# Will this change to a Trainium2 kernel pass its check?

The kernel runs 3 model parts in a row (persimmon, moonl, qwen317) on the 8 cores of one Trainium2 chip. It is written with Tile and Bass and kept as a source tree under src/, which a build step joins into one file. The check builds it, runs it in the instruction-level simulator with the race detector on, and compares the outputs with a reference. The source before the change passes.

## The change

~~~diff
--- a/src/common/consts.py
+++ b/src/common/consts.py
@@ -3,7 +3,7 @@
 from src.common.types import ALU, BF, CORES, F32, MASKED, OWN, P
 ROWS = [("persimmon_g_a", 16), ("persimmon_b_a", 16)]
 LATER = [("moonl_g_a", 12)]
-BLOCKS = [("persimmon_g_m", 16), ("persimmon_b_m", 16), ("persimmon_b_up", 8), ("moonl_g_c", 3), ("moonl_g_m", 12), ("qwen317_g_a", 16)]
+BLOCKS = [("persimmon_g_m", 16), ("persimmon_b_m", 16), ("moonl_g_c", 3), ("moonl_g_m", 12), ("qwen317_g_a", 16)]
 DOWN = ("persimmon_b_down", 16)
 COLS = sum(n for _, n in ROWS + LATER + BLOCKS)
 class Consts:
@@ -12,6 +12,7 @@
         self.mask = ctx.tile("mask", [P, P], BF)
         self.ones = ctx.tile("ones", [P, P], BF)
         self.pick = ctx.tile("pick", [P, OWN], BF)
+        self.kind = ctx.tile("kind", [P, 32], F32)
         self.pick_i = ctx.tile("pick_i", [P, 6, 6 * OWN], BF)
         self.vec, self.at, n = ctx.tile("vec", [P, COLS], F32), {}, 0
         for name, count in ROWS + LATER + BLOCKS:
@@ -34,6 +35,9 @@
         g = ctx.nc.gpsimd
         g.memset(self.mask[:], 0.0)
         g.affine_select(self.mask[:], self.mask[:], pattern=[[-1, P]], compare_op=ALU.is_ge, fill=MASKED, base=0, channel_multiplier=1)
+        g.memset(self.kind[:], 0.0)
+        for n in range(4):
+            g.affine_select(self.kind[:], self.kind[:], pattern=[[-1, 32]], compare_op=ALU.not_equal, fill=1.0, base=-32 * n, channel_multiplier=1)
     def picks(self, ctx, behind):
         g = ctx.nc.gpsimd
         ops = [g.memset(self.pick[:], 0.0)]
@@ -54,7 +58,7 @@
     def later(self, ctx):
         nc, count = ctx.nc, sum(n for _, n in BLOCKS)
         nc.vector.tensor_copy(self.cols(*LATER[0]), self.raw[:])
-        turned = ctx.mem.bank("vecT", [P, count + DOWN[1]], BF, 7)
+        turned = ctx.mem.bank("vecT", [P, count + DOWN[1]], BF, 5)
         nc.tensor.transpose(turned[:], self.rows[:], self.ident[: count + DOWN[1], : count + DOWN[1]])
         nc.vector.tensor_copy(self.vec[:, COLS - count :], turned[:, :count])
         nc.vector.tensor_copy(self.b_down[:], turned[:, count:])
--- a/src/common/places.py
+++ b/src/common/places.py
@@ -9,6 +9,8 @@
     "source": _const(9248, 96), "vec_rows": _const(1632, 256), "vec_raw": _const(1888, 32), "vec_down": _const(1920, 64), "pick_i": _const(2848, 1152),
     "stats": (160 / 1024, *((2144 + 160 * i) / 1024 for i in range(4))),
     "rows": _const(4000, 4096),
+    "b_up_row": _const(4000, 2048), "gb": _const(6048, 1024), "products": (0.5, 7072 / 1024, 7584 / 1024), "kind": _const(1984, 128), "rank": _const(2112, 32),
+    "b_up_kinds": _const(16800, 64), "root_kinds": _const(16864, 32),
     "x_own": _const(8096, 4096),
     "q_raw": _const(8096, 1024), "q_raw_row": _const(9472, 1024), "own_row": _const(9120, 64), "head": _const(9184, 32), "head_block": _const(9216, 32),
     "table": _const(12192, 3072), "swing": _const(15264, 1536),
@@ -28,7 +30,8 @@
     "cs": (0.375, A + 46), "gain_swap": (0.125, A + 46.375), "gains": (0.25, A + 46.5), "gain_row": (0.25, A + 46.75),
     "shift": (1 / 32, A + 56.5 - 1 / 32), "minus_mean": (1 / 32, A + 46.75), "unit": (0.1875, A + 46.5), "shift_row": (0.75, W + 126.5),
     "sq2": (3, A + 51), "x1_hi": (3, A + 56.5), "x1_lo": (3, A + 32), "mean2": (0.375, A + 45), "root2": (0.375, A + 45.375),
-    "x1": (8, A + 24), "h2": (3, A + 36), "h2_all": (9, A, A + 3, A + 9, A + 15),
+    "rank_values": (0.375, A + 45.75), "rank_rounded": (0.1875, A + 46.125), "rank_all": (1.5, A + 36), "root_col": (1 / 32, A + 37.5, A + 37.5 + 1 / 32),
+    "x1": (8, A + 24), "h2": (3.1875, A + 24), "h2_all": (6, A, A + 6, A + 12, A + 18),
     "hid": (12, A + 39), "relu": (1.5, A + 51, A + 52.5, A + 54), "y0": (4, A + 51),
     "part": (6, A + 56, A + 32), "arrived": (6, *(A + 6 * a for a in range(4))),
 }
--- a/src/persimmon/attention.py
+++ b/src/persimmon/attention.py
@@ -3,7 +3,7 @@
 from src.common.arena import Banks
 from src.common.types import BF, CORES, ENGINES, F32, P
 from src.persimmon import config as c
-from src.persimmon import heads, ln1, oproj, qkv, start
+from src.persimmon import heads, ln1, ln2, oproj, qkv, start
 BEHIND, AHEAD = 2, 2
 def scores(ctx, plan, i, h, ring):
     nc, n = ctx.nc, 128 * (i + 1)
@@ -23,7 +23,7 @@
         for h, pT in heads:
             lo = 64 * (h % 2)
             ctx.nc.tensor.matmul(out[lo : lo + 64, :], plan.v[:, k, 64 * h : 64 * h + 64], pT[:, k, :], start=k == 0, stop=k == i)
-def run(ctx, plan, begin_next):
+def run(ctx, plan, late, begin_next):
     nc = ctx.nc
     plan.qT, plan.kT = ctx.tile("qT", [P, c.MY_HEADS, c.TOKENS], BF), ctx.tile("kT", [P, c.PAIRS, c.TOKENS], BF)
     nc.vector.memset(plan.qT[:], 0.0)
@@ -70,6 +70,9 @@
                     turns.dve_norm()
                 elif i == c.TILES - 3 and h == 0:
                     minus = oproj.shift(ctx, plan)
+                    late()
+                elif i == c.TILES - 3 and h == 1:
+                    ln2.kinds(ctx, plan)
                 softmax.exp(ctx, p[:, :n], s[:, :n], one)
                 if project:
                     if h == 2:
@@ -98,7 +101,7 @@
         for on in ("act", "dve"):
             turn_next(ps_t2, on)
             mix_next("dve")
-        for begin in begin_next:
+        for begin in [*begin_next, *ln2.products(ctx, plan, 7)]:
             begin()
         warm.pe(ctx, 2, plan.w_o[0][:, 0, :])
 
--- a/src/persimmon/down.py
+++ b/src/persimmon/down.py
@@ -24,7 +24,7 @@
     nc, n, cols = ctx.nc, c.MY_TOKENS, slice(512 * a, 512 * a + 512)
     y = ring.next([n, 512], F32)
     sums.groups(ctx, y, lambda i: plan.arrived[a][:, i, :], range(c.TILES), False)
-    nc.vector.tensor_tensor(plan.y[:, cols], y[:], plan.x1[:, cols], ALU.add)
+    nc.vector.scalar_tensor_tensor(plan.y[:, cols], y[:], plan.scale[:], plan.x1[:, cols], ALU.mult, ALU.add)
 def run(ctx, plan, done, after):
     plan.sent, plan.arrived = [], [ctx.tile("arrived", [P, c.TILES, 512], BF) for _ in range(CHUNKS)]
     plan.y = ctx.tile("y0", [c.MY_TOKENS, c.WIDTH], BF)
--- a/src/persimmon/ln2.py
+++ b/src/persimmon/ln2.py
@@ -1,19 +1,50 @@
-from src.common import evac, norms, warm
+from src.common import evac
 from src.common.arena import Banks
-from src.common.exchange import gather_chunks
-from src.common.types import ACT, ALU, BF, ENGINES, F32, P
+from src.common.exchange import Exchange
+from src.common.types import ACT, ALU, AX, BF, CORES, ENGINES, F32, P
 from src.persimmon import config as c
 from src.persimmon import oproj
 from src.persimmon.oproj import PARTS
-CHUNKS = (2, 4, 4, 6)
+CHUNK = 4
+RANK = 32
+FOURTH = c.MY_HIDDEN // 4
+def kinds(ctx, plan):
+    nc, kind = ctx.nc, ctx.const.kind
+    plan.rank = ctx.tile("rank", [P, 4], F32)
+    for n, (of, negate) in enumerate(((slice(0, 3), False), (slice(3, 6), True), (slice(1, 6, 3), True), (slice(2, 6, 3), True))):
+        nc.vector.tensor_reduce(plan.rank[:, n : n + 1], kind[:, of], axis=AX.X, op=ALU.add, negate=negate)
+    plan.gb = ctx.tile("gb", [P, c.KT, RANK], BF)
+    nc.vector.memset(plan.gb[:], 0.0)
+    for n, name in enumerate(("persimmon_b_m", "persimmon_g_m")):
+        nc.vector.tensor_copy(plan.gb[:, :, 3 * n : 3 * n + 3], ctx.const.cols(name, c.KT).unsqueeze(2).broadcast_to([P, c.KT, 3]))
+    plan.b_up_kinds, plan.root_kinds = ctx.tile("b_up_kinds", [1, RANK], BF), ctx.tile("root_kinds", [P, 1], BF)
+    nc.vector.memset(plan.b_up_kinds[:], 0.0)
+    nc.vector.memset(plan.b_up_kinds[:, 0:3], 1.0)
+    nc.vector.tensor_tensor(plan.root_kinds[:], kind[:, 0:1], kind[:, 1:2], ALU.add)
+def products(ctx, plan, bank):
+    nc, ps = ctx.nc, ctx.mem.bank("products", [P, FOURTH], F32, bank)
+    rows = lambda a: slice(RANK * a, RANK * a + RANK)
+    def blocks(lo, hi):
+        for k in range(lo, hi):
+            for a in range(4):
+                cols = slice(FOURTH * (a % 2), FOURTH * (a % 2) + FOURTH)
+                nc.tensor.matmul(ps[rows(a), :], plan.gb[:, k, :], plan.w_up[a // 2][:, k, cols], start=k == 0, stop=False)
+    def finish():
+        for a in range(4):
+            nc.tensor.matmul(ps[rows(a), :], plan.b_up_kinds[:], plan.b_up[:, FOURTH * a : FOURTH * a + FOURTH], start=False, stop=True)
+        rounded, plan.products = (ctx.tile("products", [P, FOURTH], BF) for _ in range(2))
+        nc.vector.tensor_copy(rounded[:], ps[:])
+        nc.vector.scalar_tensor_tensor(plan.products[:], rounded[:], plan.rank[:, 3:4], ps[:], ALU.mult, ALU.add)
+    return [lambda: blocks(0, c.KT), finish]
 def run(ctx, plan):
     nc, n, ps, last = ctx.nc, c.MY_TOKENS, plan.x1_ps, len(PARTS) - 1
-    own, sq, hi, lo = (ctx.tile(name, [P, c.KT, n], BF) for name in ("h2", "sq2", "x1_hi", "x1_lo"))
-    plan.x1_halves = hi, lo
+    own, sq, hi, lo = (ctx.tile(name, [P, count, n], BF) for name, count in (("h2", c.KT + 1), ("sq2", c.KT), ("x1_hi", c.KT), ("x1_lo", c.KT)))
+    plan.x1_halves, plan.ranks = (hi, lo), own[:, c.KT, :]
     mean, root = ctx.tile("mean2", [P, n], F32), ctx.tile("root2", [P, n], F32)
     sums = [ctx.mem.bank("sum2", [P, n], F32, bank) for bank in (4, 5)]
     part = lambda tile, b: tile[:, slice(*PARTS[b]), :]
-    wide = lambda row, count: row[:].unsqueeze(1).broadcast_to([P, count, n])
+    chunks = [(lo, lo + CHUNK, ctx.tile("h2_all", [P, CORES, CHUNK * n], BF)) for lo in range(0, c.KT, CHUNK)]
+    plan.ranks_all = ctx.tile("rank_all", [P, CORES, n], BF)
     def add_up(b):
         for total, values in zip(sums, (hi, sq)):
             for m in range(*PARTS[b]):
@@ -22,37 +53,43 @@
         for m in range(*PARTS[b]):
             nc.vector.scalar_tensor_tensor(lo[:, m, :], ps[b][:, m - PARTS[b][0], :], ctx.const.b_down[:, m : m + 1], hi[:, m, :],
                                            ALU.add, ALU.subtract)
-    def scale(first, last):
-        nc.vector.tensor_tensor(own[:, first:last, :], own[:, first:last, :], wide(root, last - first), ALU.mult)
-        for m in range(first, last):
-            evac.affine(ctx, own[:, m, :], own[:, m, :], ctx.const.col("persimmon_g_m", m), ctx.const.col("persimmon_b_m", m))
-    with ctx.tc.manual_schedule(engines=ENGINES):
+    with Exchange(ctx, [tile[:] for _, _, tile in chunks] + [plan.ranks_all[:]], "ln2") as ex, ctx.tc.manual_schedule(engines=ENGINES):
+        waiting = list(chunks)
         for b in range(len(PARTS)):
             oproj.bank(ctx, plan, b)
             nc.vector.tensor_copy(part(hi, b), ps[b][:])
+            for m in range(*PARTS[b]):
+                evac.copy(ctx, own[:, m, :], hi[:, m, :], ctx.const.col("persimmon_g_m", m), on="act" if m % 2 else "dve")
             nc.scalar.activation(part(sq, b), part(hi, b), ACT.Square)
             if b:
                 add_up(b - 1)
-            if b < last - 1:
+            if waiting[0][1] == PARTS[b][1]:
+                first, behind, tile = waiting.pop(0)
+                ex.gather(tile[:], own[:, first:behind, :].rearrange("p k t -> p (k t)"))
+            if b < last:
                 rest(b)
         add_up(last)
-        warm.pe(ctx, 18, plan.w_up[0][:, 0, :])
         nc.scalar.mul(mean[:], sums[0][:], 1.0 / c.WIDTH)
         nc.vector.tensor_tensor(root[:], mean[:], mean[:], ALU.mult)
         nc.vector.scalar_tensor_tensor(root[:], sums[1][:], 1.0 / c.WIDTH, root[:], ALU.mult, ALU.subtract)
-        norms.inverse_root(ctx, root[:], root[:], c.EPS)
-        done = 0
-        for b, (first, behind) in enumerate(PARTS):
-            nc.vector.tensor_tensor(part(own, b), ps[b][:], wide(mean, behind - first), ALU.subtract)
-            for end in (2, 6, 10, c.KT):
-                if done < end <= behind:
-                    scale(done, end)
-                    done = end
-        rest(last - 1)
+        nc.scalar.activation(root[:], root[:], ACT.Ln, bias=ctx.const.eps[c.EPS][:])
+        nc.scalar.activation(root[:], root[:], ACT.Exp, scale=0.5)
+        values, rounded = ctx.tile("rank_values", [P, n], F32), ctx.tile("rank_rounded", [P, n], BF)
+        nc.vector.tensor_scalar_mul(values[:], mean[:], plan.rank[:, 1:2])
+        nc.vector.scalar_tensor_tensor(values[:], root[:], plan.rank[:, 0:1], values[:], ALU.mult, ALU.add)
+        nc.vector.tensor_copy(rounded[:], values[:])
+        nc.vector.scalar_tensor_tensor(plan.ranks, rounded[:], plan.rank[:, 2:3], values[:], ALU.mult, ALU.add)
         rest(last)
-        plan.hg, plan.hg_arrived = gather_chunks(ctx, "ln2", "h2_all", own[:].rearrange("p k t -> p (k t)"), n, CHUNKS)
+        plan.hg_arrived = ex.gather(plan.ranks_all[:], plan.ranks)
+        plan.hg = chunks
 def residual(ctx, plan):
-    nc, n, ring = ctx.nc, c.MY_TOKENS, Banks(ctx, "x1", [6, 7, 4, 5])
+    nc, n, ring = ctx.nc, c.MY_TOKENS, Banks(ctx, "x1", [6, 4, 5, 7])
+    roots, plan.scale = ctx.mem.bank("root", [n, 1], F32, 7), ctx.tile("root_col", [n, 1], F32)
+    nc.tensor.matmul(roots[:], plan.ranks[0:RANK, :], plan.root_kinds[0:RANK, :], start=True, stop=True)
+    square = ctx.tile("root_col", [n, 1], F32)
+    nc.vector.tensor_copy(plan.scale[:], roots[:])
+    nc.vector.tensor_tensor(square[:], plan.scale[:], plan.scale[:], ALU.mult)
+    nc.vector.reciprocal(plan.scale[:], square[:])
     plan.x1 = ctx.tile("x1", [n, c.WIDTH], F32)
     for a in range(c.WIDTH // 512):
         rows = ring.next([n, 512], F32)
--- a/src/persimmon/loads.py
+++ b/src/persimmon/loads.py
@@ -32,6 +32,9 @@
     plan.b_qkv = ctx.tile("b_qkv", [1, 3, c.MY_COLS], BF)
     for n, name in enumerate("qkv"):
         small(ctx, plan.b_qkv[:, n, :], ctx.ins[f"persimmon_b_{name}"].unsqueeze(0), "gpsimd")
+def bias_up(ctx, plan):
+    plan.b_up = ctx.tile("b_up_row", [1, c.MY_HIDDEN], BF)
+    small(ctx, plan.b_up[:], ctx.ins["persimmon_b_up"].unsqueeze(0), "gpsimd")
 def columns(ctx, weight, name, shape, count, order):
     tiles = []
     for a in range(count):
--- a/src/persimmon/up.py
+++ b/src/persimmon/up.py
@@ -2,6 +2,7 @@
 from src.common.pipeline import Pipeline
 from src.common.types import ACT, ALU, BF, CORES, F32, OWN, P
 from src.persimmon import config as c
+from src.persimmon import ln2
 GROUPS = ((0, 1, 2), (3,), (4,), (5,), (6,), (7,))
 RING, RELUS = 6, 3
 def run(ctx, plan):
@@ -24,18 +25,20 @@
                 for m, half, y in ys:
                     for k in range(lo, hi):
                         w = plan.w_up[m // 4][:, k, 128 * (m % 4) : 128 * (m % 4) + 128]
-                        last = nc.tensor.matmul(y[:], w, h4[:, 4 * half : 4 * half + 4, k - lo, :], start=k == 0, stop=k == c.KT - 1)
-                    if hi == c.KT:
-                        _square(ctx, plan, s, m, half, y, s.add("full", last), relus)
-        s.finish([*plan.w_up, *(h for _, _, h in plan.hg)], "full")
-        s.finish([ctx.const.vec, *banks], "act")
+                        nc.tensor.matmul(y[:], w, h4[:, 4 * half : 4 * half + 4, k - lo, :], start=k == 0, stop=False)
+            for m, half, y in ys:
+                rows, cols = slice(ln2.RANK * (m // 2), ln2.RANK * (m // 2) + ln2.RANK), slice(128 * (m % 2), 128 * (m % 2) + 128)
+                last = nc.tensor.matmul(y[:], plan.products[rows, cols], plan.ranks_all[rows, 4 * half : 4 * half + 4, :], start=False, stop=True)
+                _square(ctx, plan, s, m, half, y, s.add("full", last), relus)
+        s.finish([*plan.w_up, plan.products, plan.ranks_all, *(h for _, _, h in plan.hg)], "full")
+        s.finish(banks, "act")
         s.finish([plan.hid, *relus], "dve")
 def _square(ctx, plan, s, m, half, y, full, relus):
     nc, done = ctx.nc, s.count["act"]
     r = relus[done % RELUS]
     s.wait("act", "full", full)
     s.wait("act", "dve", done - RELUS + 1)
-    ready = s.add("act", nc.scalar.activation(r[:], y[:], ACT.Relu, bias=ctx.const.col("persimmon_b_up", m), scale=1.0))
+    ready = s.add("act", nc.scalar.activation(r[:], y[:], ACT.Relu))
     out = plan.hid[:, m, :, 4 * half : 4 * half + 4, :].rearrange("p i r j -> p r i j")
     r4 = r[:].rearrange("p r (i j) -> p r i j", j=OWN)
     s.wait("dve", "act", ready)
--- a/src/schedule.py
+++ b/src/schedule.py
@@ -29,12 +29,14 @@
     loads.biases(ctx, plan)
     loads.own_rows(ctx, plan)
     ctx.const.load_later(ctx)
+    loads.bias_up(ctx, plan)
     loads.o(ctx, plan)
-    attention.run(ctx, plan, oproj.begin(ctx, plan))
-    loads.up(ctx, plan)
+    def late():
+        loads.up(ctx, plan)
+        ctx.const.later(ctx)
+    attention.run(ctx, plan, late, oproj.begin(ctx, plan))
     loads.down(ctx, plan)
     ctx.stage()
-    ctx.const.later(ctx)
     oproj.receive(ctx, plan)
     ln2.run(ctx, plan)
     ctx.stream.hold(plan.hg_arrived)
~~~

## Review

The change adds tiles to src/common/places.py and moves const.later and loads.up into the attention. How does places.py lay out the bytes, and which tiles lie beside the new offsets?

~~~text
$ cat -n src/common/places.py | sed -n '1,60p'
1	SBUF_KB = 207.5
2	W, A = 16.5, 145.0
3	def _const(byte, size):
4	    return (size / 1024, byte / 1024)
5	CONST = {
6	    "ident": _const(0, 256), "mask": _const(256, 256), "ones": _const(512, 256), "pick": _const(768, 32),
7	    "first_rows": _const(8096, 4096),
8	    "vec": _const(800, 480), "eps": (32 / 1024, 1280 / 1024, 1312 / 1024), "own16": _const(1344, 32), "own": _const(1376, 192),
9	    "source": _const(9248, 96), "vec_rows": _const(1632, 256), "vec_raw": _const(1888, 32), "vec_down": _const(1920, 64), "pick_i": _const(2848, 1152),
10	    "stats": (160 / 1024, *((2144 + 160 * i) / 1024 for i in range(4))),
11	    "rows": _const(4000, 4096),
12	    "x_own": _const(8096, 4096),
13	    "q_raw": _const(8096, 1024), "q_raw_row": _const(9472, 1024), "own_row": _const(9120, 64), "head": _const(9184, 32), "head_block": _const(9216, 32),
14	    "table": _const(12192, 3072), "swing": _const(15264, 1536),
15	    "m_turn_k": _const(12192, 512), "m_turn_q": _const(12704, 512), "m_cs": _const(13216, 256),
16	    "spread": _const(7840, 256), "q_table": _const(13472, 2048), "of_batch": _const(15520, 1024),
17	}
18	PERSIMMON = {
19	    "w_qk_in": (4, *(W + 24 + 4 * n for n in range(4))), "w_v_in": (4, W + 40, W + 44), "w_qkv": (24, W),
20	    "w_o": (16, *(W + 24 + 16 * a for a in range(4))),
21	    "w_up": (16, *(W + 88.5 + 16 * m for m in range(2))),
22	    "w_down": (8, W, W + 8, W + 16, W + 120.5),
23	    "h": (24, A), "b_qkv": (1.5, A + 59.5), "bias": (1.5, W + 124.5), "moments": (1 / 32, 1568 / 1024, 1600 / 1024, 2784 / 1024, 2816 / 1024), "b_col": (1, A + 57),
24	    "x_half": (2, W + 88.5, W + 90.5), "x": (4, *(W + 92.5 + 4 * i for i in range(5))), "n1": (4, *(W + 112.5 + 4 * i for i in range(3))),
25	    "qT": (6, A + 24), "kT": (3, A + 30), "v": (3, A + 33), "sq": (2, A + 36), "qn": (2, A + 38, A + 40), "turned": (1, A + 42, A + 43),
26	    "tmp": (2, A + 44), "p": (1.5, A + 47, A + 48.5, A + 50), "pT": (1.5, A + 51.5, A + 53, A + 54.5),
27	    "one": (1 / 32, *(A + 56 + i / 32 for i in range(15))), "mix_out": (3, A + 56.5), "mix_in": (3, A + 59.5),
28	    "cs": (0.375, A + 46), "gain_swap": (0.125, A + 46.375), "gains": (0.25, A + 46.5), "gain_row": (0.25, A + 46.75),
29	    "shift": (1 / 32, A + 56.5 - 1 / 32), "minus_mean": (1 / 32, A + 46.75), "unit": (0.1875, A + 46.5), "shift_row": (0.75, W + 126.5),
30	    "sq2": (3, A + 51), "x1_hi": (3, A + 56.5), "x1_lo": (3, A + 32), "mean2": (0.375, A + 45), "root2": (0.375, A + 45.375),
31	    "x1": (8, A + 24), "h2": (3, A + 36), "h2_all": (9, A, A + 3, A + 9, A + 15),
32	    "hid": (12, A + 39), "relu": (1.5, A + 51, A + 52.5, A + 54), "y0": (4, A + 51),
33	    "part": (6, A + 56, A + 32), "arrived": (6, *(A + 6 * a for a in range(4))),
34	}
35	MOONL = {
36	    "m_w_q": (54, W + 24), "m_w_kv": (10.5, W + 78),
37	    "m_w_lift": (18, W + 88.5), "m_w_kT": (9, W + 106.5),
38	    "m_w_o": (12, W, W + 12, A + 39),
39	    "m_w_gu": (24, W + 24), "m_w_down": (12, W + 48),
40	    "m_n1": (3, W + 115.5), "m_h": (2, W + 118.5), "m_lat_own": (1, W + 120.5), "m_lat": (5, A), "m_latT": (5, A + 5),
41	    "m_qT": (2, A + 10), "m_rot": (1.5, A + 12), "m_t1": (3, A + 13.5), "m_t2": (3, W + 121.5), "m_rotT": (1, W + 124.5),
42	    "m_qL": (5.75, A + 32), "m_p": (1.25, A + 56, A + 57.25, A + 58.5), "m_pT": (2, A + 18, A + 20), "m_mixL": (5.75, A + 24),
43	    "m_mixT": (2, A + 30), "m_one": (1 / 32, *(A + 55 + i / 32 for i in range(16))), "m_sq": (1, A + 38),
44	    "m_x3": (6, A + 32), "m_h3": (2, A), "m_sqT": (2, A + 2), "m_x3_hi": (2, A + 4), "m_x3_lo": (2, A + 6), "m_root": (0.5, A + 8), "m_h3_all": (7.5, W + 88.5, W + 91, W + 96),
45	    "m_hid": (5, A + 44), "m_hid_last": (0.125, A + 15), "m_th": (1.25, A + 10, A + 11.25), "m_gate": (1.25, A + 12.5, A + 13.75),
46	    "m_part": (3, W + 103.5, W + 88.5, A + 55, A + 58, W + 91.5), "m_arrived": (3, A, A + 3, A + 6, A + 16, A + 19), "m_y1": (3, W + 116),
47	}
48	QWEN = {
49	    "k_past": (4, A + 10, W + 106.5, W + 84, W + 110.5), "v_past": (16, W),
50	    "q_kT": (8, W + 16, A + 24), "q_w_qkv": (16, W + 60), "q_w_o": (8, W + 76),
51	    "q_x_own": (0.75, A + 9.25), "q_mine": (1 / 32, A + 9), "q_xT_own": (0.375, W + 119), "q_xT": _const(4000, 3072), "q_yT": (0.375, W + 119.5),
52	    "q_sqT": (3, W + 121), "q_h": (1, W + 31), "q_halves": (1, W + 32), "q_part": (1, W + 35), "q_arrived": (4, A + 39), "q_y2": (1, W + 44), "q_one": (0.125, W + 45),
53	    "q_qk": (1, W + 45.125), "q_u": (1, W + 46.125), "q_t": (1, W + 28), "q_sq2": (1, W + 29), "q_qkv": (0.75, W + 30),
54	    "q_qm": (1, A + 10), "q_p": (1, A + 11), "q_pT": (1, A + 12), "q_dot": (0.5, A + 13), "q_fresh": (0.0625, A + 13.5),
55	    "q_mix": (0.1875, A + 13.625),
56	}
57	PLACES = CONST | PERSIMMON | MOONL | QWEN
~~~

The change's layout lines put h2_all in four slots of 6 KB from A to A+24 and h2 as 3.1875 KB at A+24. How does the attention order its engines, and which banks and tiles are live where late and kinds are inserted?

~~~text
$ cat -n src/persimmon/attention.py | sed -n '1,80p'
1	from concourse import mybir
2	from src.common import evac, softmax, turn, warm
3	from src.common.arena import Banks
4	from src.common.types import BF, CORES, ENGINES, F32, P
5	from src.persimmon import config as c
6	from src.persimmon import heads, ln1, oproj, qkv, start
7	BEHIND, AHEAD = 2, 2
8	def scores(ctx, plan, i, h, ring):
9	    nc, n = ctx.nc, 128 * (i + 1)
10	    s = ring.next([P, max(n, 512)], F32)
11	    for a in range(0, n, 512):
12	        b = min(a + 512, n)
13	        nc.tensor.matmul(s[:, a:b], plan.qT[:, h, 128 * i : 128 * i + 128], plan.kT[:, h // 2, a:b], start=True, stop=b < n)
14	    nc.tensor.matmul(s[:, n - 128 : n], ctx.const.ident[:], ctx.const.mask[:], start=False, stop=True)
15	    return s
16	def turn_p(ctx, i, p, ps_t, on="act"):
17	    ps, pT = ps_t.next([P, c.TILES, P], BF), ctx.tile("pT", [P, c.TILES, P], BF)
18	    turn.blocks(ctx, ps, p, 0, i + 1)
19	    evac.copy(ctx, pT[:, : i + 1, :], ps[:, : i + 1, :], on=on)
20	    return pT
21	def mix(ctx, plan, i, heads, out):
22	    for k in range(i + 1):
23	        for h, pT in heads:
24	            lo = 64 * (h % 2)
25	            ctx.nc.tensor.matmul(out[lo : lo + 64, :], plan.v[:, k, 64 * h : 64 * h + 64], pT[:, k, :], start=k == 0, stop=k == i)
26	def run(ctx, plan, begin_next):
27	    nc = ctx.nc
28	    plan.qT, plan.kT = ctx.tile("qT", [P, c.MY_HEADS, c.TOKENS], BF), ctx.tile("kT", [P, c.PAIRS, c.TOKENS], BF)
29	    nc.vector.memset(plan.qT[:], 0.0)
30	    plan.v = ctx.tile("v", [P, c.TILES, c.MY_COLS], BF)
31	    plan.send = ctx.tile("mix_out", [P, CORES, c.PAIRS, c.TILES, 16], BF)
32	    plan.h = ctx.tile("h", [P, c.KT, c.TOKENS], BF)
33	    ps_qk, ps_v, ps_t, ps_m = (Banks(ctx, name, [bank]) for name, bank in (("qk", 0), ("v", 1), ("turn", 6), ("mix", 7)))
34	    ps_t2 = Banks(ctx, "turn", [0, 6])
35	    one_bank, two_banks, ps_ln = Banks(ctx, "s", [2, 3, 4]), Banks(ctx, "s2", [2, 4]), Banks(ctx, "ln1", [5])
36	    waiting, turned_p, pending = [], [], []
37	    def scale_next():
38	        if pending:
39	            softmax.scale(ctx, *pending.pop())
40	    def turn_next(ring, on="act"):
41	        i, h, p = waiting.pop(0)
42	        turned_p.append((i, h, turn_p(ctx, i, p, ring, on)))
43	    def mix_next(on):
44	        (i, h, first), (_, _, second) = turned_p.pop(0), turned_p.pop(0)
45	        out = ps_m.next([P, P], F32)
46	        mix(ctx, plan, i, ((h, first), (h + 1, second)), out)
47	        evac.copy(ctx, plan.send[:, :, h // 2, i, :], out[:].rearrange("p (s j) -> p s j", j=16), on=on)
48	    with ctx.tc.manual_schedule(engines=ENGINES | {mybir.EngineType.Pool}):
49	        turned = start.run(ctx, plan)
50	        for i in range(c.TILES):
51	            project = qkv.Project(ctx, plan, i + AHEAD, ps_qk, ps_v) if i + AHEAD < c.TILES else None
52	            stats = ln1.Moments(ctx, plan, i + AHEAD + 1) if i + AHEAD + 1 < c.TILES else None
53	            turns = heads.Turn(ctx, plan, project) if project else None
54	            for h in range(c.MY_HEADS):
55	                n, p, one = 128 * (i + 1), ctx.tile("p", [P, c.TOKENS], BF), ctx.tile("one", [P, 4], F32)
56	                s = scores(ctx, plan, i, h, one_bank if n <= 512 else two_banks)
57	                if not project and len(turned_p) > 1:
58	                    mix_next("dve")
59	                if len(waiting) >= BEHIND:
60	                    turn_next(ps_t if project else ps_t2)
61	                waiting.append((i, h, p))
62	                softmax.top(ctx, s[:, :n], one)
63	                scale_next()
64	                pending.append((p[:, :n], one))
65	                if stats and h < 2:
66	                    stats.take(2 * h, 2 * h + 2)
67	                elif stats and h == 2:
68	                    normed = ln1.rows(ctx, plan, i + AHEAD + 1, moments)
69	                elif project and h == 3:
70	                    turns.dve_norm()
71	                elif i == c.TILES - 3 and h == 0:
72	                    minus = oproj.shift(ctx, plan)
73	                softmax.exp(ctx, p[:, :n], s[:, :n], one)
74	                if project:
75	                    if h == 2:
76	                        turns.act_square()
77	                    project.quarter(h)
78	                if h == 2:
79	                    if project:
80	                        turns.dve_sum()
~~~

The change moves vecT to bank 5, which attention.py line 35 gives to the ring ln1, and puts late at i of c.TILES-3, in the branches of attention.py lines 65 to 72. What remains of the attention loop, when is bank 5 last used, and what runs on bank 7 after it?

~~~text
$ cat -n src/persimmon/attention.py | sed -n '76,110p'
76	                        turns.act_square()
77	                    project.quarter(h)
78	                if h == 2:
79	                    if project:
80	                        turns.dve_sum()
81	                    if i + 1 < c.TILES:
82	                        qkv.transpose(ctx, plan, i + 1, turned[i + 1], ps_m if project else ps_v)
83	                if stats and h == 1:
84	                    moments = stats.root()
85	                if stats and h > 1:
86	                    ln1.transpose(ctx, plan, i + AHEAD + 1, normed, h - 2, ps_ln, "act")
87	                if project and h == 2:
88	                    turns.act_root()
89	                if project and h == 3:
90	                    turned[project.i] = turns.pool_turn(nc.gpsimd)
91	                    project.keep_v()
92	                if project and len(turned_p) > 1:
93	                    mix_next("act")
94	                if i == c.TILES - 1 or not project and h < 2:
95	                    warm.pe(ctx, 1, plan.w_o[0][:, 0, :], 1)
96	        oproj.shift_row(ctx, plan, minus, 1)
97	        scale_next()
98	        for on in ("act", "dve"):
99	            turn_next(ps_t2, on)
100	            mix_next("dve")
101	        for begin in begin_next:
102	            begin()
103	        warm.pe(ctx, 2, plan.w_o[0][:, 0, :])
~~~

The change imports Exchange into ln2.py and calls ex.gather once per chunk and once for the ranks. How does exchange.py count semaphores and order the sends with the arrivals?

~~~text
$ cat -n src/common/exchange.py | sed -n '1,80p'
1	from concourse import mybir
2	from concourse.replica_groups import get_cc_xor_peer_info
3	from src.common import order
4	from src.common.types import BF, CORES, GROUP, OWN, P
5	class Exchange:
6	    def __init__(self, ctx, outs, stream):
7	        self.ctx = ctx
8	        self.block = ctx.tc.collective(replica_groups=GROUP, shared_outs=outs, sems=len(outs), stream=stream)
9	    def __enter__(self):
10	        self.handle, self.sent = self.block.__enter__(), 0
11	        return self
12	    def __exit__(self, *error):
13	        return self.block.__exit__(*error)
14	    def _send(self, out, in_, **pattern):
15	        cc, sem = self.handle, self.handle.sems[self.sent]
16	        self.sent += 1
17	        inc = cc.remote_dma_broadcast_einops(out, in_, remote_sem=sem, **pattern)
18	        self.trigger = cc.last_trigger
19	        return cc.wait_inc(sem, inc, acquire=[out])
20	    def gather(self, out, in_, pattern="R p f -> S p R f", **sizes):
21	        return self._send(out, in_, repeat=pattern, sizes=sizes or None)
22	    def scatter(self, out, in_, pattern="R p S f -> S p R f", **sizes):
23	        return self._send(out, in_, rearrange=pattern, sizes=sizes or None)
24	def gather(ctx, stream, out, in_, pattern="R p f -> S p R f", **sizes):
25	    with Exchange(ctx, [out], stream) as ex:
26	        wait = ex.gather(out, in_, pattern, **sizes)
27	    ctx.trigger = ex.trigger
28	    return wait
29	def scatter(ctx, stream, out, in_, pattern="R p S f -> S p R f", **sizes):
30	    with Exchange(ctx, [out], stream) as ex:
31	        wait = ex.scatter(out, in_, pattern, **sizes)
32	    ctx.trigger = ex.trigger
33	    return wait
34	def gather_chunks(ctx, stream, place, own, n, counts):
35	    cuts = [sum(counts[:k]) for k in range(len(counts) + 1)]
36	    chunks = [(lo, hi, ctx.tile(place, [P, CORES, (hi - lo) * n], BF)) for lo, hi in zip(cuts, cuts[1:])]
37	    with Exchange(ctx, [tile[:] for _, _, tile in chunks], stream) as ex:
38	        for lo, hi, tile in chunks:
39	            last = ex.gather(tile[:], own[:, lo * n : hi * n])
40	    return chunks, last
41	def to_rank0(ctx, stream, pieces, wholes, own=lambda: None, then=lambda: None, engines=(mybir.EngineType.Pool, mybir.EngineType.SP)):
42	    tc = ctx.tc
43	    with tc.collective(replica_groups=GROUP, shared_outs=wholes, sems=1, stream=stream) as cc:
44	        (got,) = cc.sems
45	        for arm in tc.SwitchCoreId(list(engines), n=128):
46	            rank = arm.logical % CORES
47	            if rank:
48	                peer = get_cc_xor_peer_info(arm.logical, rank)
49	                for slot, mine in pieces:
50	                    cc.remote_dma(slot(rank), mine, remote_sem=got, pid=peer.peer_pid, routing_id=peer.peer_routing_id,
51	                                  dma_engine_mask=peer.peer_dma_mask)
52	            else:
53	                total = sum(bin(get_cc_xor_peer_info(arm.logical + r, r).peer_dma_mask).count("1") for r in range(1, CORES))
54	                cc.wait_entry_barrier(synchronizes=wholes)
55	                own()
56	                cc.wait_inc(got, total * len(pieces), acquire=wholes)
57	                then()
58	class Publish:
59	    def __init__(self, ctx, name, n, y, blocks, direct=False):
60	        self.ctx, self.name, at, half = ctx, name, 0, y.shape[-1] // 2
61	        whole = ctx.nc.dram_tensor(f"whole_{name}", [sum(hi - lo for lo, hi in blocks), CORES, OWN, y.shape[-1]], BF)
62	        self.pieces, self.own, self.stores = [], [], []
63	        for lo, hi in blocks:
64	            part, mine, one = whole[at : at + hi - lo], y[OWN * lo : OWN * hi, :], hi - lo == 1
65	            self.pieces.append((lambda rank, part=part, one=one: part[0, rank] if one else part[:, rank], mine))
66	            if direct:
67	                rows = [(ctx.outs[n][128 * i + OWN : 128 * i + 128, :], part[i - lo, 1:].rearrange("r j f -> (r j) f")) for i in range(lo, hi)]
68	                self.own += [(ctx.outs[n][128 * i : 128 * i + OWN, :], y[OWN * i : OWN * i + OWN, :]) for i in range(lo, hi)]
69	            else:
70	                rows = [(ctx.outs[n][128 * lo : 128 * hi, :], part.rearrange("i r j f -> (i r j) f"))]
71	                self.own.append((self.pieces[-1][0](0), mine))
72	            cuts = [slice(None)] if direct else [slice(0, half), slice(half, None)]
73	            self.stores += [(out[:, a], in_[:, a]) for out, in_ in rows for a in cuts]
74	            at += hi - lo
75	        self.flat = whole[:, :, :, :].rearrange("i r j f -> (i r j) f")
76	    def _copy(self, pairs, queue):
77	        return [queue.dma_start(out=out, in_=in_) for out, in_ in pairs]
78	    def run(self, pieces=(), wholes=()):
79	        sync = self.ctx.nc.sync
80	        to_rank0(self.ctx, f"publish_{self.name}", [*pieces, *self.pieces], [*wholes, self.flat],
~~~

The change allocates tiles by name from places.py at fixed offsets. How does arena.py give a tile its slot, and how do banks behave?

~~~text
$ cat -n src/common/arena.py | sed -n '1,80p'
1	from contextlib import ExitStack
2	from src.common.places import PLACES, SBUF_KB
3	KB = 1024
4	BANK = 2 * KB
5	SIZE = {"bfloat16": 2, "float32": 4}
6	class Arena:
7	    def __init__(self, tc):
8	        self.stack, self.count, self.turns = ExitStack(), 0, {}
9	        self.sb = self.stack.enter_context(tc.sbuf_pool(name="arena", bufs=1))
10	        self.ps = self.stack.enter_context(tc.psum_pool(name="banks", bufs=1))
11	    def _tag(self, name):
12	        self.count += 1
13	        return f"{name}_{self.count}"
14	    def tile(self, name, shape, dtype):
15	        size, *slots = PLACES[name]
16	        turn = self.turns[name] = self.turns.get(name, -1) + 1
17	        offset, need = int(slots[turn % len(slots)] * KB), SIZE[dtype.name]
18	        for n in shape[1:]:
19	            need *= n
20	        assert need <= size * KB and offset + need <= SBUF_KB * KB and offset % 32 == 0, (name, need, size, offset)
21	        return self.sb.tile(shape, dtype, name=name, tag=self._tag(name), offset=offset)
22	    def bank(self, name, shape, dtype, bank):
23	        return self.ps.tile(shape, dtype, name=name, tag=self._tag(name), offset=bank * BANK)
24	    def close(self):
25	        self.stack.close()
26	class Banks:
27	    def __init__(self, ctx, name, banks):
28	        self.mem, self.name, self.banks, self.turn = ctx.mem, name, list(banks), 0
29	    def next(self, shape, dtype):
30	        bank = self.banks[self.turn % len(self.banks)]
31	        self.turn += 1
32	        return self.mem.bank(self.name, shape, dtype, bank)
~~~

places.py line 33 gives part a second slot from A+32 of 6 KB, ending at A+38, and the change puts root_col at A+37.5. When does down.py allocate and fill that part slot, and is plan.scale still read after it?

~~~text
$ cat -n src/persimmon/down.py | sed -n '1,60p'
1	from src.common import sums
2	from src.common.arena import Banks
3	from src.common.exchange import Exchange
4	from src.common.pipeline import Pipeline
5	from src.common.types import ALU, BF, ENGINES, F32, OWN, P
6	from src.persimmon import config as c
7	from src.persimmon import ln2
8	CHUNKS = c.WIDTH // 512
9	HALVES = ((0, 1, 2, 3), (4, 5))
10	def section(ctx, plan, a, tiles, part, pipe, ring):
11	    nc, banks = ctx.nc, [ring.next([P, 512], F32) for _ in tiles]
12	    with pipe.section() as s:
13	        for i, y in zip(tiles, banks):
14	            for k in range(c.HT):
15	                last = nc.tensor.matmul(y[:], plan.hid[:, k, i].rearrange("p r j -> p (r j)"), plan.w_down[a][:, k, :],
16	                                        start=k == 0, stop=k == c.HT - 1)
17	            engine, copy = (("act", nc.scalar.copy), ("dve", nc.vector.tensor_copy))[i % 2]
18	            s.wait(engine, "full", s.add("full", last))
19	            s.add(engine, copy(part[:, i, :], y[:]))
20	            s.finish([y], engine)
21	        s.finish([plan.hid, plan.w_down[a]], "full")
22	        s.finish([part], "act", "dve")
23	def collect(ctx, plan, a, ring):
24	    nc, n, cols = ctx.nc, c.MY_TOKENS, slice(512 * a, 512 * a + 512)
25	    y = ring.next([n, 512], F32)
26	    sums.groups(ctx, y, lambda i: plan.arrived[a][:, i, :], range(c.TILES), False)
27	    nc.vector.tensor_tensor(plan.y[:, cols], y[:], plan.x1[:, cols], ALU.add)
28	def run(ctx, plan, done, after):
29	    plan.sent, plan.arrived = [], [ctx.tile("arrived", [P, c.TILES, 512], BF) for _ in range(CHUNKS)]
30	    plan.y = ctx.tile("y0", [c.MY_TOKENS, c.WIDTH], BF)
31	    pipe, ring, banks = Pipeline(ctx, "down"), Banks(ctx, "down", range(6)), Banks(ctx, "sum", [6])
32	    def finish(a):
33	        if a >= 0:
34	            collect(ctx, plan, a, banks)
35	            done(a)
36	    with Exchange(ctx, [t[:] for t in plan.arrived], "down") as ex, ctx.tc.manual_schedule(engines=ENGINES):
37	        ln2.residual(ctx, plan)
38	        for a in range(CHUNKS):
39	            part = ctx.tile("part", [P, c.TILES, 512], BF)
40	            section(ctx, plan, a, HALVES[0], part, pipe, ring)
41	            finish(a - 1)
42	            section(ctx, plan, a, HALVES[1], part, pipe, ring)
43	            plan.sent.append(ex.scatter(plan.arrived[a][:], part[:], "R (S j) i f -> S (R j) i f", j=OWN))
44	            after(a)
45	    return lambda: finish(CHUNKS - 1)
~~~

down.py lines 38 to 45 show part for chunk 1 allocated from A+32 before finish(0), and collect reads plan.scale at A+37.5 after that; the overlap is thus a live hazard. down.py line 39 sizes part from c.TILES and 512 columns, and places.py line 33 gives it 6 KB. What are TILES, MY_TOKENS, MY_HIDDEN and the other sizes in the configuration?

~~~text
$ grep -rnE = src/persimmon/config.py
2:TOKENS, WIDTH, HEADS, HEAD, HIDDEN = 768, 2048, 32, 64, 8192
3:ROT = 16
4:EPS = 1e-5
5:SCALE = 0.125
6:TILES = TOKENS // 128
7:KT = WIDTH // 128
8:MY_HEADS = HEADS // CORES
9:PAIRS = MY_HEADS // 2
10:MY_COLS = MY_HEADS * HEAD
11:MY_TOKENS = TILES * OWN
12:MY_HIDDEN = HIDDEN // CORES
13:HT = MY_HIDDEN // 128
14:EIGHT = ("core_a", "core_b", "hbm")
15:SHARDS = {
~~~

config.py lines 2 to 13 make TOKENS 768 and so TILES 6, hence part at 6 times 512 times 2 is 6144 bytes, from A+32 to A+38, over root_col. arena.py lines 14 to 21 pass a fixed offset and a fresh tag to sbuf_pool.tile, so overlap is decided in the library. Which docs line states what happens to an older tile whose bytes a later tile at an offset takes, while the older tile is still used?

~~~text
$ grep -rnE '(tile|tiles|pool).{0,120}offset=|offset.{0,80}(older|earlier|later) tile|used after.{0,40}tile' docs
(library or docs, not printed)
~~~

The listing pointed to docs/trainium-docs/programming-models/02-tile.md lines 29 to 61, the rule for tiles placed at offsets. What does that page say of an older tile read after a newer tile has taken its bytes?

~~~text
$ cat -n docs/trainium-docs/programming-models/02-tile.md | sed -n '46,64p'
(library or docs, not printed)
~~~

02-tile.md line 48 states, for tiles placed with offset=, that the first write to one waits for the last use of any tile written before it on those bytes; line 62 adds the case of a single instruction whose source and destination are two overlapping tiles, which ends the build in a deadlock. down.py line 39 takes the part slots in turn. Which lines in src allocate tiles named part, root_col, x1 or mix_in, so that the slot of part for each chunk is fixed?

~~~text
$ grep -rnE '"(part|root_col|x1|mix_in|arrived|y0|m_sq|m_one)"' src
src/moonl/latent.py:9:        plan.one = ctx.tile("m_one", [P, 8], F32)
src/moonl/latent.py:10:    sq = ctx.tile("m_sq", [n, 512], BF)
src/moonl/latent.py:24:    nc, n, one = ctx.nc, c.MY_TOKENS, ctx.tile("m_one", [P, 8], F32)
src/moonl/latent.py:28:    sq = ctx.tile("m_sq", [n, 512], BF)
src/moonl/attention.py:48:                p, one = ctx.tile("m_p", [c.ROWS, c.TOKENS], BF), ctx.tile("m_one", [P, 8], F32)
src/common/places.py:27:    "one": (1 / 32, *(A + 56 + i / 32 for i in range(15))), "mix_out": (3, A + 56.5), "mix_in": (3, A + 59.5),
src/common/places.py:31:    "x1": (8, A + 24), "h2": (3, A + 36), "h2_all": (9, A, A + 3, A + 9, A + 15),
src/common/places.py:32:    "hid": (12, A + 39), "relu": (1.5, A + 51, A + 52.5, A + 54), "y0": (4, A + 51),
src/common/places.py:33:    "part": (6, A + 56, A + 32), "arrived": (6, *(A + 6 * a for a in range(4))),
src/common/places.py:43:    "m_mixT": (2, A + 30), "m_one": (1 / 32, *(A + 55 + i / 32 for i in range(16))), "m_sq": (1, A + 38),
src/persimmon/down.py:29:    plan.sent, plan.arrived = [], [ctx.tile("arrived", [P, c.TILES, 512], BF) for _ in range(CHUNKS)]
src/persimmon/down.py:30:    plan.y = ctx.tile("y0", [c.MY_TOKENS, c.WIDTH], BF)
src/persimmon/down.py:39:            part = ctx.tile("part", [P, c.TILES, 512], BF)
src/persimmon/ln2.py:55:    nc, n, ring = ctx.nc, c.MY_TOKENS, Banks(ctx, "x1", [6, 7, 4, 5])
src/persimmon/ln2.py:56:    plan.x1 = ctx.tile("x1", [n, c.WIDTH], F32)
src/persimmon/oproj.py:32:    plan.mix = ctx.tile("mix_in", [P, CORES, c.PAIRS * c.MY_TOKENS], BF)
~~~

The overlap of root_col with part is now settled by read lines. Does the check stop on that cycle?

## Verdict

1. The change adds plan.scale as root_col at A+37.5, written in residual and read in collect (down.py line 27) for each chunk. Before, the addition at line 27 had only y and x1 as inputs.
2. down.py line 39 allocates part for each chunk. places.py line 33 gives it slots A+56 and A+32, and the grep showed no other tile named part, so chunk 1 takes A+32. config.py lines 2 and 6 give TILES 768/128 = 6, so part is 6*512*2 = 6144 bytes, A+32 to A+38. It covers root_col.
3. 02-tile.md line 48: the first write to part waits for the last use of plan.scale. That use is collect for chunk 3, in the finish returned at line 45. It needs chunk 3's exchange, which follows the sections of chunk 1 in program order. Chunk 1's part therefore waits for work behind itself: a cycle.
4. The vecT move to bank 5 lies after its ln1 use, since attention.py line 52 makes stats None from i of 3. h2 at A+24 lies under x1 at A+24 to A+32; the release of the sends' source was not read and stays open. The chunk waits in the exchange and the five semaphores are open, too.
5. The cycle in step 3 weighs most: deadlock, likely at the build.

Forecast: deadlock.

## The check

~~~text
tile_stack_persimmon_moonl_qwen317.py: 46 modules, 1920 lines
E   concourse.bass_interp.DeadlockException: Deadlock detected!
E   Tile part_2697 (needed by I-6002, InstRemoteWaitInc from src/common/pipeline.py:18) is waiting for a slot of tag 'part_365' of pool 'arena' (bufs=1); live tiles on the bytes of that tag's free slots: root_col_2569.
E   Tile m_w_o_2789 (needed by I-6027, InstRemoteWaitInc from src/common/stream.py:14) is waiting for a slot of tag 'm_w_o_375' of pool 'arena' (bufs=1); live tiles on the bytes of that tag's free slots: w_down_1593.
E   Tile m_w_o_2945 (needed by I-6060, InstRemoteWaitInc from src/common/stream.py:14) is waiting for a slot of tag 'm_w_o_395' of pool 'arena' (bufs=1); live tiles on the bytes of that tag's free slots: w_down_1593, w_down_1598.
E   If tiles on the same bytes must be live at the same time, give one of them other bytes, for example with offset= or a larger ring window.
Core 0 deadlocked waiting for tile slot part_2697 (space=SB, bytes=786432, tag=Some("part_365_arena_95")) in I-6002
Core 0 deadlocked waiting for tile slot m_w_o_2789 (space=SB, bytes=1572864, tag=Some("m_w_o_375_arena_95")) in I-6027
Core 0 deadlocked waiting for tile slot m_w_o_2945 (space=SB, bytes=1572864, tag=Some("m_w_o_395_arena_95")) in I-6060
(cores stuck: [0]; every core's waits and its program are in check.log)
1 failed
~~~

## Finding the cause

The output answers the question: the check stopped at the build, with part_2697 waiting on the bytes of root_col_2569. One cure is to give root_col other bytes. Which bytes do the changed layout lines leave free while plan.scale lives?

~~~text
$ cat -n src/common/places.py | sed -n '5,38p'
5	CONST = {
6	    "ident": _const(0, 256), "mask": _const(256, 256), "ones": _const(512, 256), "pick": _const(768, 32),
7	    "first_rows": _const(8096, 4096),
8	    "vec": _const(800, 480), "eps": (32 / 1024, 1280 / 1024, 1312 / 1024), "own16": _const(1344, 32), "own": _const(1376, 192),
9	    "source": _const(9248, 96), "vec_rows": _const(1632, 256), "vec_raw": _const(1888, 32), "vec_down": _const(1920, 64), "pick_i": _const(2848, 1152),
10	    "stats": (160 / 1024, *((2144 + 160 * i) / 1024 for i in range(4))),
11	    "rows": _const(4000, 4096),
12	    "b_up_row": _const(4000, 2048), "gb": _const(6048, 1024), "products": (0.5, 7072 / 1024, 7584 / 1024), "kind": _const(1984, 128), "rank": _const(2112, 32),
13	    "b_up_kinds": _const(16800, 64), "root_kinds": _const(16864, 32),
14	    "x_own": _const(8096, 4096),
15	    "q_raw": _const(8096, 1024), "q_raw_row": _const(9472, 1024), "own_row": _const(9120, 64), "head": _const(9184, 32), "head_block": _const(9216, 32),
16	    "table": _const(12192, 3072), "swing": _const(15264, 1536),
17	    "m_turn_k": _const(12192, 512), "m_turn_q": _const(12704, 512), "m_cs": _const(13216, 256),
18	    "spread": _const(7840, 256), "q_table": _const(13472, 2048), "of_batch": _const(15520, 1024),
19	}
20	PERSIMMON = {
21	    "w_qk_in": (4, *(W + 24 + 4 * n for n in range(4))), "w_v_in": (4, W + 40, W + 44), "w_qkv": (24, W),
22	    "w_o": (16, *(W + 24 + 16 * a for a in range(4))),
23	    "w_up": (16, *(W + 88.5 + 16 * m for m in range(2))),
24	    "w_down": (8, W, W + 8, W + 16, W + 120.5),
25	    "h": (24, A), "b_qkv": (1.5, A + 59.5), "bias": (1.5, W + 124.5), "moments": (1 / 32, 1568 / 1024, 1600 / 1024, 2784 / 1024, 2816 / 1024), "b_col": (1, A + 57),
26	    "x_half": (2, W + 88.5, W + 90.5), "x": (4, *(W + 92.5 + 4 * i for i in range(5))), "n1": (4, *(W + 112.5 + 4 * i for i in range(3))),
27	    "qT": (6, A + 24), "kT": (3, A + 30), "v": (3, A + 33), "sq": (2, A + 36), "qn": (2, A + 38, A + 40), "turned": (1, A + 42, A + 43),
28	    "tmp": (2, A + 44), "p": (1.5, A + 47, A + 48.5, A + 50), "pT": (1.5, A + 51.5, A + 53, A + 54.5),
29	    "one": (1 / 32, *(A + 56 + i / 32 for i in range(15))), "mix_out": (3, A + 56.5), "mix_in": (3, A + 59.5),
30	    "cs": (0.375, A + 46), "gain_swap": (0.125, A + 46.375), "gains": (0.25, A + 46.5), "gain_row": (0.25, A + 46.75),
31	    "shift": (1 / 32, A + 56.5 - 1 / 32), "minus_mean": (1 / 32, A + 46.75), "unit": (0.1875, A + 46.5), "shift_row": (0.75, W + 126.5),
32	    "sq2": (3, A + 51), "x1_hi": (3, A + 56.5), "x1_lo": (3, A + 32), "mean2": (0.375, A + 45), "root2": (0.375, A + 45.375),
33	    "rank_values": (0.375, A + 45.75), "rank_rounded": (0.1875, A + 46.125), "rank_all": (1.5, A + 36), "root_col": (1 / 32, A + 37.5, A + 37.5 + 1 / 32),
34	    "x1": (8, A + 24), "h2": (3.1875, A + 24), "h2_all": (6, A, A + 6, A + 12, A + 18),
35	    "hid": (12, A + 39), "relu": (1.5, A + 51, A + 52.5, A + 54), "y0": (4, A + 51),
36	    "part": (6, A + 56, A + 32), "arrived": (6, *(A + 6 * a for a in range(4))),
37	}
38	MOONL = {
~~~

The output names root_col and part; the bytes at 2784 and 2816 belong to moments in the first layout print. Which lines of src use moments, stats or root_col, so that those bytes can be judged free after the attention?

~~~text
$ grep -rnE '"moments"|"stats"|"root_col"|"rank"|Moments\(|plan\.scale' src
src/common/places.py:10:    "stats": (160 / 1024, *((2144 + 160 * i) / 1024 for i in range(4))),
src/common/places.py:12:    "b_up_row": _const(4000, 2048), "gb": _const(6048, 1024), "products": (0.5, 7072 / 1024, 7584 / 1024), "kind": _const(1984, 128), "rank": _const(2112, 32),
src/common/places.py:25:    "h": (24, A), "b_qkv": (1.5, A + 59.5), "bias": (1.5, W + 124.5), "moments": (1 / 32, 1568 / 1024, 1600 / 1024, 2784 / 1024, 2816 / 1024), "b_col": (1, A + 57),
src/common/places.py:33:    "rank_values": (0.375, A + 45.75), "rank_rounded": (0.1875, A + 46.125), "rank_all": (1.5, A + 36), "root_col": (1 / 32, A + 37.5, A + 37.5 + 1 / 32),
src/persimmon/down.py:27:    nc.vector.scalar_tensor_tensor(plan.y[:, cols], y[:], plan.scale[:], plan.x1[:, cols], ALU.mult, ALU.add)
src/persimmon/start.py:15:    stats, normed, turned = [ln1.Moments(ctx, plan, i) for i in range(3)], {}, {}
src/persimmon/ln2.py:13:    plan.rank = ctx.tile("rank", [P, 4], F32)
src/persimmon/ln2.py:87:    roots, plan.scale = ctx.mem.bank("root", [n, 1], F32, 7), ctx.tile("root_col", [n, 1], F32)
src/persimmon/ln2.py:89:    square = ctx.tile("root_col", [n, 1], F32)
src/persimmon/ln2.py:90:    nc.vector.tensor_copy(plan.scale[:], roots[:])
src/persimmon/ln2.py:91:    nc.vector.tensor_tensor(square[:], plan.scale[:], plan.scale[:], ALU.mult)
src/persimmon/ln2.py:92:    nc.vector.reciprocal(plan.scale[:], square[:])
src/persimmon/attention.py:52:            stats = ln1.Moments(ctx, plan, i + AHEAD + 1) if i + AHEAD + 1 < c.TILES else None
src/persimmon/heads.py:50:        self.one = ctx.tile("stats", [P, 40], F32)
src/persimmon/ln1.py:6:        self.ctx, self.out, st = ctx, ctx.tile("moments", [P, 3], F32), ctx.tile("stats", [P, 40], F32)
~~~

The output also lists two m_w_o tiles waiting for slots of their own tag while w_down tiles live on those bytes, which likely follow from the stopped section. Does check.log name any other live tile or cause beside root_col and w_down?

~~~text
$ grep -rnE 'live tiles|waiting for|Error|assert|Deadlock' check.log
2:Core 0, ins I-6003, InstRemoteWaitInc from src/common/pipeline.py:18 deadlocked waiting for instruction I-6002, InstRemoteWaitInc from src/common/pipeline.py:18 to start in instruction I-6003
3:Core 0, ins I-6004, InstRemoteWaitInc from src/common/pipeline.py:18 deadlocked waiting for instruction I-6003, InstRemoteWaitInc from src/common/pipeline.py:18 to start in instruction I-6004
4:Core 0, ins I-6005, InstRemoteWaitInc from src/common/pipeline.py:18 deadlocked waiting for instruction I-6004, InstRemoteWaitInc from src/common/pipeline.py:18 to start in instruction I-6005
5:Core 0, ins I-6006, InstNoOp from src/common/pipeline.py:18 deadlocked waiting for instruction I-6002, InstRemoteWaitInc from src/common/pipeline.py:18 to start in instruction I-6006
6:Core 0, ins I-6006, InstNoOp from src/common/pipeline.py:18 deadlocked waiting for instruction I-6003, InstRemoteWaitInc from src/common/pipeline.py:18 to start in instruction I-6006
7:Core 0, ins I-6006, InstNoOp from src/common/pipeline.py:18 deadlocked waiting for instruction I-6004, InstRemoteWaitInc from src/common/pipeline.py:18 to start in instruction I-6006
8:Core 0, ins I-6006, InstNoOp from src/common/pipeline.py:18 deadlocked waiting for instruction I-6005, InstRemoteWaitInc from src/common/pipeline.py:18 to start in instruction I-6006
9:Core 0, ins I-2703, BassTileCriticalSection from src/common/pipeline.py:18 deadlocked waiting for instruction I-6002, InstRemoteWaitInc from src/common/pipeline.py:18 to start in instruction I-2703
10:Core 0, ins I-2703, BassTileCriticalSection from src/common/pipeline.py:18 deadlocked waiting for instruction I-6006, InstNoOp from src/common/pipeline.py:18 to start in instruction I-2703
11:Core 0, ins I-2703, BassTileCriticalSection from src/common/pipeline.py:18 deadlocked waiting for instruction I-6003, InstRemoteWaitInc from src/common/pipeline.py:18 to start in instruction I-2703
12:Core 0, ins I-2703, BassTileCriticalSection from src/common/pipeline.py:18 deadlocked waiting for instruction I-6004, InstRemoteWaitInc from src/common/pipeline.py:18 to start in instruction I-2703
13:Core 0, ins I-2703, BassTileCriticalSection from src/common/pipeline.py:18 deadlocked waiting for instruction I-6005, InstRemoteWaitInc from src/common/pipeline.py:18 to start in instruction I-2703
14:Core 0, ins I-2744, InstRemoteWaitInc from src/common/pipeline.py:22 deadlocked waiting for instruction I-2703, BassTileCriticalSection from src/common/pipeline.py:18 to start in instruction I-2744
15:Core 0, ins I-2745, InstRemoteWaitInc from src/common/pipeline.py:22 deadlocked waiting for instruction I-2703, BassTileCriticalSection from src/common/pipeline.py:18 to start in instruction I-2745
16:Core 0, ins I-2745, InstRemoteWaitInc from src/common/pipeline.py:22 deadlocked waiting for instruction I-2744, InstRemoteWaitInc from src/common/pipeline.py:22 to start in instruction I-2745
[cut]
~~~

The output puts the stop at part, a tile of down.py; plan.scale is read last in the finish that down.run returns. Which lines of ln1.py allocate and use moments?

~~~text
$ cat -n src/persimmon/ln1.py | sed -n '1,30p'
1	from src.common import evac, norms, turn
2	from src.common.types import ACT, ALU, BF, F32, P
3	from src.persimmon import config as c
4	class Moments:
5	    def __init__(self, ctx, plan, i):
6	        self.ctx, self.out, st = ctx, ctx.tile("moments", [P, 3], F32), ctx.tile("stats", [P, 40], F32)
7	        self.per = st[:, 0:24].rearrange("p (a b) -> p a b", b=6)
8	        self.chunks = [x[:, a : a + 512] for x in plan.xs[i] for a in range(0, x.shape[1], 512)]
9	    def take(self, lo, hi):
10	        for n in range(lo, hi):
11	            self.ctx.nc.vector.bn_stats(self.per[:, n, :], self.chunks[n])
12	        if hi == len(self.chunks):
13	            self.ctx.nc.vector.bn_aggr(self.out[:, 0:2], self.per)
14	    def root(self):
15	        norms.inverse_root(self.ctx, self.out[:, 1:2], self.out[:, 1:2], c.EPS)
16	        return self.out
17	def rows(ctx, plan, i, m, on="dve"):
18	    nc, n, at = ctx.nc, ctx.tile("n1", [P, c.WIDTH], BF), 0
19	    if on == "act":
20	        nc.vector.tensor_scalar(m[:, 2:3], m[:, 0:1], m[:, 1:2], -1.0, ALU.mult, ALU.mult)
21	    for x in plan.xs[i]:
22	        out, at = n[:, at : at + x.shape[1]], at + x.shape[1]
23	        if on == "act":
24	            nc.scalar.activation(out, x[:], ACT.Identity, bias=m[:, 2:3], scale=m[:, 1:2])
25	        else:
26	            (nc.vector if on == "dve" else nc.gpsimd).tensor_scalar(out, x[:], m[:, 0:1], m[:, 1:2], ALU.subtract, ALU.mult)
27	    return n
28	def transpose(ctx, plan, i, n, half, ring, on):
29	    ps = ring.next([P, 8, P], BF)
30	    turn.blocks(ctx, ps, n, 8 * half, 8, c.KT)
~~~

In the matches printed, check.log shows the same chain through pipeline.py lines 18 and 22 and adds no other live tile. The places.py listing and the grep show moments on bytes 2784 to 2848, taken by ln1.py line 6. Does root_col on those bytes let the build pass?

The message says that part_2697 waits for a slot while root_col_2569 lives on its bytes. places.py line 33 puts root_col at A+37.5, and line 36 gives part a second slot of 6 KB at A+32, that is A+32 to A+38. ln2.py lines 87 to 92 write plan.scale before the chunk loop; down.py line 27 reads it for each of the chunks, and the last read comes in the finish returned by down.run. The part of chunk 1 has to wait for that last read, which lies behind chunk 1 itself, so the scheduler finds a cycle. The change's root_col entry set it off. The m_w_o waits on w_down likely follow, since the down sections cannot run.

~~~diff
--- a/src/common/places.py
+++ b/src/common/places.py
@@ -30,7 +30,7 @@
     "cs": (0.375, A + 46), "gain_swap": (0.125, A + 46.375), "gains": (0.25, A + 46.5), "gain_row": (0.25, A + 46.75),
     "shift": (1 / 32, A + 56.5 - 1 / 32), "minus_mean": (1 / 32, A + 46.75), "unit": (0.1875, A + 46.5), "shift_row": (0.75, W + 126.5),
     "sq2": (3, A + 51), "x1_hi": (3, A + 56.5), "x1_lo": (3, A + 32), "mean2": (0.375, A + 45), "root2": (0.375, A + 45.375),
-    "rank_values": (0.375, A + 45.75), "rank_rounded": (0.1875, A + 46.125), "rank_all": (1.5, A + 36), "root_col": (1 / 32, A + 37.5, A + 37.5 + 1 / 32),
+    "rank_values": (0.375, A + 45.75), "rank_rounded": (0.1875, A + 46.125), "rank_all": (1.5, A + 36), "root_col": (1 / 32, 2784 / 1024, 2816 / 1024),
     "x1": (8, A + 24), "h2": (3.1875, A + 24), "h2_all": (6, A, A + 6, A + 12, A + 18),
     "hid": (12, A + 39), "relu": (1.5, A + 51, A + 52.5, A + 54), "y0": (4, A + 51),
     "part": (6, A + 56, A + 32), "arrived": (6, *(A + 6 * a for a in range(4))),
~~~

The two root_col tiles lie on bytes of moments, which ln1 uses in the attention, so part no longer waits for plan.scale. The build likely goes through and the check likely passes; the open points of the exchange sources remain a small risk.

~~~text
tile_stack_persimmon_moonl_qwen317.py: 46 modules, 1920 lines
Relative error of output 0 in the simulator: 3.818e-03
Relative error of output 1 in the simulator: 5.253e-03
Relative error of output 2 in the simulator: 5.517e-03
1 passed
~~~

## Why

In places.py the change puts root_col at A+37.5, inside the second slot of part, A+32 to A+38. ln2.py fills plan.scale, a root_col tile, before the chunk loop of down.py, and collect reads it for each chunk, last in the finish that down.run returns. By 02-tile.md, the first write to a tile placed with offset= waits for the last use of tiles written there before it; so the part of chunk 1, which takes that slot, waits for reads later in program order. The build stopped with part_2697 waiting and root_col_2569 live. Moving only the root_col entry made the check pass; it moved both root_col tiles, so the runs do not separate them. To carry away: plan.scale, read for every chunk, failed inside a slot of part; x1 and, after the patch, plan.scale held outside both slots.

Read before the verdict: src/common/places.py:1-60, src/persimmon/attention.py:1-80, src/persimmon/attention.py:76-110, src/common/exchange.py:1-80, src/common/arena.py:1-80, src/persimmon/down.py:1-60, docs/trainium-docs/programming-models/02-tile.md:46-64.
